# Will this change to a Trainium2 kernel pass its check?

The kernel runs 3 model parts in a row (gptneo, difft, gpt2xl) on the 8 cores of one Trainium2 chip. It is written with Tile and Bass and kept as a source tree under src/, which a build step joins into one file. The check builds it, runs it in the instruction-level simulator with the race detector on, and compares the outputs with a reference. The source before the change passes.

## The change

~~~diff
--- a/src/difft/enter.py
+++ b/src/difft/enter.py
@@ -4,16 +4,17 @@
 from src.common.world import ACT, ALU, AX
 from src.difft.config import CHUNKS, CUT, EPS, HEAD_GAIN, KT, PIECES, WIDTH
 from src.difft.plan import P
-def constants(k):
+def load(k):
     nc, a, ins = k.nc, k.arena, k.ins
     consts.averager(k, "d_mean", WIDTH)
     for n in ("cos", "sin"):
         nc.gpsimd.dma_start(out=a.new(f"d_{n}")[:], in_=ins[P + n][:, :].rearrange("(j p) e -> p j e", p=128))
-    gh, ghb = a.new("d_gh"), a.new("d_ghb")
-    nc.gpsimd.dma_start(out=ghb[:], in_=ins[P + "g_h"][:].partition_broadcast(128))
-    nc.vector.tensor_scalar(out=gh[:], in0=ghb[:], scalar1=HEAD_GAIN, scalar2=None, op0=ALU.mult)
-    lam, x, c = a.new("d_lam"), a.new("d_lamx"), a.new("d_cut")
-    nc.gpsimd.dma_start(out=lam[:].rearrange("p a e -> p (a e)"), in_=ins[P + "lam"][:, :].flatten().partition_broadcast(128))
+    nc.gpsimd.dma_start(out=a.new("d_ghb")[:], in_=ins[P + "g_h"][:].partition_broadcast(128))
+    nc.gpsimd.dma_start(out=a.new("d_lam")[:].rearrange("p a e -> p (a e)"), in_=ins[P + "lam"][:, :].flatten().partition_broadcast(128))
+def constants(k):
+    nc, a = k.nc, k.arena
+    nc.vector.tensor_scalar(out=a.new("d_gh")[:], in0=a.get("d_ghb")[:], scalar1=HEAD_GAIN, scalar2=None, op0=ALU.mult)
+    lam, x, c = a.get("d_lam"), a.new("d_lamx"), a.new("d_cut")
     pairs = lam[:].rearrange("p (a b) e -> p a b e", b=2)
     nc.vector.tensor_tensor(out=x[:], in0=pairs[:, :, 0, :], in1=pairs[:, :, 1, :], op=ALU.mult)
     nc.vector.tensor_reduce(out=c[:, 0:2], in_=x[:], axis=AX.X, op=ALU.add)
--- a/src/difft/plan.py
+++ b/src/difft/plan.py
@@ -7,15 +7,15 @@
 def every(stage):
     return tuple(f"d{s}.{stage}" for s in CHUNKS)
 TILES = {
-    "d_mean": ([128, 128], F32, "d.const", every("mid")),
+    "d_mean": ([128, 128], F32, "d.load", every("mid")),
     "d_gh": ([128, DV], F32, "d.const", every("attn")),
-    "d_ghb": ([128, DV], BF16, "d.const", "d.const"),
-    "d_lam": ([128, 4, DQ], BF16, "d.const", "d.const"),
+    "d_ghb": ([128, DV], BF16, "d.load", "d.const"),
+    "d_lam": ([128, 4, DQ], BF16, "d.load", "d.const"),
     "d_lamx": ([128, 2, DQ], F32, "d.const", "d.const"),
     "d_cut": ([128, 4], F32, "d.const", every("attn")),
-    "d_cos": ([128, 4, 48], BF16, "d.const", every("qkv")),
-    "d_sin": ([128, 4, 48], BF16, "d.const", every("qkv")),
-    "d_h": ([128, KT, 128], BF16, "dA.qkv", every("qkv"), 2),
+    "d_cos": ([128, 4, 48], BF16, "d.load", every("qkv")),
+    "d_sin": ([128, 4, 48], BF16, "d.load", every("qkv")),
+    "d_h": ([128, KT, 128], BF16, "dA.qkv", every("qkv")),
     "d_rope": ([128, 2, 384], F32, "dA.qkv", every("qkv")),
     "d_qk": ([128, 2 * PAIR, DQ], BF16, "dA.qkv", every("qkv"), 2),
     "d_qT": ([DQ, PAIR, 512], BF16, "dA.qkv", every("attn")),
--- a/src/gptneo/config.py
+++ b/src/gptneo/config.py
@@ -7,6 +7,6 @@
 CHUNKS = {"A": A, "B": B}
 PARTS = {"A": A.part("gA", 0, 2), "B": B.part("gB", 2, 2), "C": B.part("gC", 4, 1)}
 PIECES = 2
-NORM_PIECES = 1
+NORM_PIECES = 2
 WHOLE = {"A": "gA", "B": "gB", "C": "gB"}
 
--- a/src/gptneo/mlp.py
+++ b/src/gptneo/mlp.py
@@ -3,17 +3,20 @@
 from src.common.spread import gathered
 from src.common.world import ACT, F32
 from src.gptneo.config import KT, MT, NORM_PIECES, PARTS, PIECES, WHOLE
+AHEAD = 2
 def up(k, chunk):
     nc, a, n = k.nc, k.arena, chunk.name
     hid, w, b = a.new(f"{n}_hid"), k.w["g_wup"], k.vec["gptneo_b_up"]
     x = gathered(k, n, KT, NORM_PIECES)
-    for m in range(MT):
-        out = a.bank("mm", [128, 8, chunk.own], F32)
+    for m0 in range(0, MT, AHEAD):
+        ms = range(m0, m0 + AHEAD)
+        outs = [a.bank("mm", [128, 8, chunk.own], F32) for _ in ms]
         for lo, hi in ((0, KT // 2), (KT // 2, KT)):
-            chain(nc, out, [(w(kt)[:, m * 128 : (m + 1) * 128], x(kt)) for kt in range(lo, hi)], lo == 0, hi == KT)
-            if hi == KT:
-                nc.scalar.activation(out=hid[:, m, :, :], in_=out, func=ACT.Gelu_apprx_tanh, bias=b[:, m : m + 1], scale=1.0)
-            yield
+            for m, out in zip(ms, outs):
+                chain(nc, out, [(w(kt)[:, m * 128 : (m + 1) * 128], x(kt)) for kt in range(lo, hi)], lo == 0, hi == KT)
+                if hi == KT:
+                    nc.scalar.activation(out=hid[:, m, :, :], in_=out, func=ACT.Gelu_apprx_tanh, bias=b[:, m : m + 1], scale=1.0)
+                yield
 def down(k, part):
     a = k.arena
     chunk, own = PARTS[part]
--- a/src/gptneo/norm.py
+++ b/src/gptneo/norm.py
@@ -18,7 +18,7 @@
 def standard(k, chunk):
     for j in chunk.range:
         xn = k.arena.new(f"g_xn{j}")
-        on = "a" if j == chunk.range[-1] else "v"
+        on = "v" if j == chunk.first else "a"
         standardize(k, k.arena.get(f"g_x{j}")[:], xn[:], 128, WIDTH, EPS, on, xn[:])
         yield
 def run(k, chunk):
--- a/src/order.py
+++ b/src/order.py
@@ -1,10 +1,11 @@
 START = """
 +g_x01 +g_gb +g_wq +g_wk +g_wv +g_x234 +g_xown
+d.load
 gA.stat gA.norm
-gA.qkv*2 gA.attn*1 gB.stat*1 gA.qkv*1 gA.attn*1 gA.qkv*1 gB.stat*1 gA.qkv*2 gB.stat
+gA.qkv*2 gA.attn*1 gB.stat*1 gA.qkv*1 gA.attn*1 gB.stat*1 gA.qkv*1 gA.attn*1 gA.qkv*2 gB.stat
 +g_wo +g_wup
-vec.turn gA.attn*2 gB.norm*5 gA.attn*1 gB.norm*5 gA.attn gB.norm
-g.own
+vec.turn gA.attn*1 gB.norm*5 gA.attn*1 gB.norm*5 gA.attn gB.norm
+g.own d.const
 gA.wo
 """
 REST = """
@@ -12,23 +13,23 @@
 gB.qkv*2 gB.attn*1 gB.qkv*1 gA.mid*2 gB.attn*1 gB.qkv*1 gA.mid gB.qkv
 gB.attn*2 gA.up*2 gB.attn*1 gA.up*2 gB.attn*1 gA.up*2 gB.attn*1 gA.up*2 gB.attn
 +d_wqkv +d_wo +d_wgu
-gB.wo d.const
-gA.up*6 gB.mid*1 gA.up gB.mid*1 gA.down*1 gB.mid gA.down
+gB.wo
+gA.up*6 gB.mid*1 gA.up gB.mid*1 gA.down*1 gB.mid gA.down*1
++d_wdown
+gA.down
 gB.up*4 gA.fin*2 gB.up*2 gA.fin*1 gB.up*6 dA.qkv*1 gB.up*2 dA.qkv gB.up
-+d_wdown
-dA.attn*1 gB.down*1 gA.fin*1 dA.attn*1 gB.down*1
-+x_k
-gA.fin dA.attn*1 gB.down*1 dA.attn gB.down*1 dA.wo gB.down
++x_k +x_wqkv
+dA.attn*1 gB.down*1 gA.fin*1 dA.attn*1 gB.down*1 gA.fin dA.attn*1 gB.down*1 dA.attn gB.down*1 dA.wo gB.down
 gC.down*2 dA.mid*1 gC.down*1 dA.mid gC.down
-+x_wqkv
-gB.fin*2 x.cache*2 gB.fin*1 dA.up*2 gC.fin*2 dA.up gC.fin*1 dA.down
-x.cache*3 dB.qkv*2 dA.fin*1 dB.attn*1 dB.qkv dA.fin dB.attn*1 dC.qkv*1 dB.attn*1 dC.qkv gB.fin
-+x_wo x.bias
+gB.fin*2 x.cache*3 gB.fin*1 x.cache*4 dA.up*2 gC.fin*2 dA.up gC.fin*1 dA.down
++x_wo
+dB.qkv*2 dA.fin*1 dB.attn*1 dB.qkv dA.fin dB.attn*1 dC.qkv*1 dB.attn*1 dC.qkv gB.fin
+x.bias
 dC.attn*1 dB.attn*1 gC.fin x.qkv*1 dC.attn*1 dB.attn dC.attn*1
 +x_v
-dB.wo x.qkv dC.attn x.cache
+dB.wo x.qkv dC.attn
+dC.wo x.cache
 +x_wup
-dC.wo
 x.attn*2 dB.mid*1 x.attn*1 dB.mid x.attn*2 dC.mid*1 x.attn*1
 +x_wdown
 dC.mid x.attn
@@ -37,9 +38,8 @@
 dB.down
 x.up
 dC.down
-dB.fin
 x.down
-dC.fin
+dB.fin*1 dC.fin dB.fin
 x.fin
 """
 TEXTS = (START, REST)
--- a/src/stages.py
+++ b/src/stages.py
@@ -99,6 +99,8 @@
         head, what = name.split(".")
         if head == "vec":
             return once(lambda: (k.vec.turn(0), k.vec.turn(1)))
+        if name == "d.load":
+            return once(lambda: d_enter.load(k))
         if name == "d.const":
             return once(lambda: d_enter.constants(k))
         if head == "x":
~~~

## Review

The diff reorders src/order.py, moves the d constants' loads into a new step d.load, holds two mm banks in src/gptneo/mlp.py and interleaves gA.attn with gA.qkv differently. Nothing has been looked at yet. This look reads src/order.py, named in the diff: what is the complete old order, and what do the star counts and plus entries stand beside?

~~~text
$ cat -n src/order.py | sed -n '1,60p'
1	START = """
2	+g_x01 +g_gb +g_wq +g_wk +g_wv +g_x234 +g_xown
3	gA.stat gA.norm
4	gA.qkv*2 gA.attn*1 gB.stat*1 gA.qkv*1 gA.attn*1 gA.qkv*1 gB.stat*1 gA.qkv*2 gB.stat
5	+g_wo +g_wup
6	vec.turn gA.attn*2 gB.norm*5 gA.attn*1 gB.norm*5 gA.attn gB.norm
7	g.own
8	gA.wo
9	"""
10	REST = """
11	+g_wdown
12	gB.qkv*2 gB.attn*1 gB.qkv*1 gA.mid*2 gB.attn*1 gB.qkv*1 gA.mid gB.qkv
13	gB.attn*2 gA.up*2 gB.attn*1 gA.up*2 gB.attn*1 gA.up*2 gB.attn*1 gA.up*2 gB.attn
14	+d_wqkv +d_wo +d_wgu
15	gB.wo d.const
16	gA.up*6 gB.mid*1 gA.up gB.mid*1 gA.down*1 gB.mid gA.down
17	gB.up*4 gA.fin*2 gB.up*2 gA.fin*1 gB.up*6 dA.qkv*1 gB.up*2 dA.qkv gB.up
18	+d_wdown
19	dA.attn*1 gB.down*1 gA.fin*1 dA.attn*1 gB.down*1
20	+x_k
21	gA.fin dA.attn*1 gB.down*1 dA.attn gB.down*1 dA.wo gB.down
22	gC.down*2 dA.mid*1 gC.down*1 dA.mid gC.down
23	+x_wqkv
24	gB.fin*2 x.cache*2 gB.fin*1 dA.up*2 gC.fin*2 dA.up gC.fin*1 dA.down
25	x.cache*3 dB.qkv*2 dA.fin*1 dB.attn*1 dB.qkv dA.fin dB.attn*1 dC.qkv*1 dB.attn*1 dC.qkv gB.fin
26	+x_wo x.bias
27	dC.attn*1 dB.attn*1 gC.fin x.qkv*1 dC.attn*1 dB.attn dC.attn*1
28	+x_v
29	dB.wo x.qkv dC.attn x.cache
30	+x_wup
31	dC.wo
32	x.attn*2 dB.mid*1 x.attn*1 dB.mid x.attn*2 dC.mid*1 x.attn*1
33	+x_wdown
34	dC.mid x.attn
35	dB.up*3 x.wo dB.up
36	dC.up
37	dB.down
38	x.up
39	dC.down
40	dB.fin
41	x.down
42	dC.fin
43	x.fin
44	"""
45	TEXTS = (START, REST)
~~~

Lines 3 to 6 of src/order.py put the third gA.attn step after all gA.qkv steps; the diff puts it after four gA.qkv steps, with two more listed behind it. The stars likely count yields of a step's generator. Which files define qkv and attn for gptneo, and who defines a.bank and gathered, called in the diff?

~~~text
$ grep -rnE 'def |import.*(qkv|attention|pipeline)|qkv\.|attention\.' src/gptneo
src/gptneo/proj.py:6:def run(k, chunk):
src/gptneo/proj.py:11:def mid(k, chunk):
src/gptneo/norm.py:5:def load(k, ring, blocks):
src/gptneo/norm.py:9:def load_gains(k, ring):
src/gptneo/norm.py:13:def load_own(k):
src/gptneo/norm.py:18:def standard(k, chunk):
src/gptneo/norm.py:24:def run(k, chunk):
src/gptneo/norm.py:34:def residual(k):
src/gptneo/mlp.py:6:def up(k, chunk):
src/gptneo/mlp.py:17:def down(k, part):
src/gptneo/plan.py:47:def loads(stream, ins):
src/gptneo/finish.py:3:def run(k, part, enter):
src/gptneo/attention.py:6:def run(k, chunk):
src/gptneo/attention.py:10:    def scores(h, i):
src/gptneo/attention.py:21:    def turn(h, i, lo, nk, p):
src/gptneo/attention.py:28:    def mix(h, i, lo, nk, pT):
src/gptneo/qkv.py:4:def run(k, chunk):
~~~

The grep lists src/gptneo/attention.py with run at line 6 and scores, turn and mix below it, and src/gptneo/qkv.py with run at line 4; it shows no definition of a.bank or gathered there. What does each gA.attn step read, per head or block, and after which work does it yield?

~~~text
$ cat -n src/gptneo/attention.py | sed -n '1,60p'
1	from src.common.ctx import chain
2	from src.common.pipeline import rounds
3	from src.common.softmax import softmax_rows
4	from src.common.world import BF16, F32
5	from src.gptneo.config import DH, HEADS
6	def run(k, chunk):
7	    nc, a = k.nc, k.arena
8	    qT, kT, v, ident = (a.get(n) for n in ("g_qT", "g_kT", "g_v", "ident"))
9	    mixT = a.new(f"{chunk.name}_mixT")
10	    def scores(h, i):
11	        lo = max(0, i - 2)
12	        nk = i - lo + 1
13	        s = a.bank("at", [128, nk * 128], F32)
14	        nc.tensor.matmul(s, lhsT=qT[:, h, i * 128 : (i + 1) * 128], rhs=kT[:, h, lo * 128 : (i + 1) * 128], start=True, stop=False)
15	        if i >= 2:
16	            nc.tensor.matmul(s[:, :128], lhsT=ident[:], rhs=a.get("mask_far")[:], start=False, stop=False)
17	        nc.tensor.matmul(s[:, (nk - 1) * 128 :], lhsT=ident[:], rhs=a.get("mask_causal")[:], start=False, stop=True)
18	        p = a.new("g_p")[:, : nk * 128]
19	        softmax_rows(k, s, p, a.new("g_stat"))
20	        return lo, nk, p
21	    def turn(h, i, lo, nk, p):
22	        ps = a.bank("tp", [128, nk * 128], BF16)
23	        for b in range(nk):
24	            nc.tensor.transpose(ps[:, b * 128 : (b + 1) * 128], p[:, b * 128 : (b + 1) * 128], ident[:])
25	        pT = a.new("g_pT")[:, : nk * 128]
26	        k.evac(pT, ps, on="va"[h])
27	        return lo, nk, pT
28	    def mix(h, i, lo, nk, pT):
29	        m = a.bank("at", [128, 128], F32)
30	        chain(nc, m, [(v[:, lo + b, h * DH : (h + 1) * DH], pT[:, b * 128 : (b + 1) * 128]) for b in range(nk)])
31	        k.evac(mixT[:, h, :, i - chunk.first, :], m.rearrange("p (r t) -> p r t", r=8), on="a")
32	        return ()
33	    yield from rounds([(h, i) for h in range(HEADS) for i in chunk.range], scores, turn, mix)
~~~

The same grep named src/gptneo/qkv.py with run at line 4, the writer behind the gA.qkv steps that the diff regroups on line 4 of src/order.py. In what order does it produce the query, key and value tiles, and how many yields does it have?

~~~text
$ cat -n src/gptneo/qkv.py | sed -n '1,40p'
1	from src.common.ctx import chain
2	from src.common.world import F32
3	from src.gptneo.config import DH, HEADS, KT, SCALE
4	def run(k, chunk):
5	    nc, a = k.nc, k.arena
6	    hT = a.get("g_hT")
7	    for h in range(HEADS):
8	        for w, out, scale, on in (("g_wq", "g_qT", SCALE, "v"), ("g_wk", "g_kT", None, "a")):
9	            ps = a.bank("mm", [128, chunk.tokens], F32)
10	            chain(nc, ps, [(k.w[w](kt)[:, h * DH : (h + 1) * DH], hT[:, kt, chunk.span]) for kt in range(KT)])
11	            k.evac(a.get(out)[:, h, chunk.span], ps, scale=scale, on=on)
12	            yield
13	        for j in chunk.range if h == 0 else ():
14	            ps = a.bank("mm", [128, HEADS * DH], F32)
15	            chain(nc, ps, [(hT[:, kt, j * 128 : (j + 1) * 128], k.w["g_wv"](kt)) for kt in range(KT)])
16	            k.evac(a.get("g_v")[:, j, :], ps, on="a")
17	            yield
~~~

attention.py line 33 drives scores, turn and mix through rounds, imported on line 2 from src/common/pipeline.py. scores reads qT and kT of head h; qkv.py lines 7 to 17 write head 1 only after head 0 and its values. Which item does the third gA.attn step score: does rounds start a new item on each yield?

~~~text
$ cat -n src/common/pipeline.py | sed -n '1,30p'
1	def rounds(items, *steps):
2	    items = list(items)
3	    state = {}
4	    for n in range(len(items) + len(steps) - 1):
5	        for i, step in enumerate(steps):
6	            if 0 <= n - i < len(items):
7	                item = items[n - i]
8	                state[item] = step(*item, *state.get(item, ()))
9	        yield
~~~

pipeline.py lines 4 to 9 start item n on yield n, so the third gA.attn step scores the third pair of (head, block). qkv.py writes q and k of head 0, then one value block per yield, then head 1. How many blocks has chunk A and how many heads are there in src/gptneo/config.py, a file of the diff?

~~~text
$ cat -n src/gptneo/config.py | sed -n '1,14p'
1	from src.common.world import Chunk
2	WIDTH, KT = 2048, 16
3	HEADS, DH = 2, 128
4	HIDDEN, MT = 1024, 8
5	EPS, SCALE = 1e-05, 0.0884
6	A, B = Chunk("gA", 0, 2), Chunk("gB", 2, 3)
7	CHUNKS = {"A": A, "B": B}
8	PARTS = {"A": A.part("gA", 0, 2), "B": B.part("gB", 2, 2), "C": B.part("gC", 4, 1)}
9	PIECES = 2
10	NORM_PIECES = 1
11	WHOLE = {"A": "gA", "B": "gB", "C": "gB"}
~~~

config.py lines 3 and 6 give HEADS 2 and chunk A with first 0 and 2 blocks, so the third pair is (1, 0). The new order gives it after four gA.qkv yields: q0, k0, v0, v1. Where are g_qT and g_kT, read in attention.py line 14, placed, and who else writes them?

~~~text
$ grep -rnE '"g_qT"|"g_kT"|"g_v"|class Chunk|NORM_PIECES|def (take|once|advance|steps|parse|play|bank|new|get|gathered|emit)\b|next\(|split\("\*|partition\("\*|rsplit' src
src/stages.py:23:def once(f):
src/gptneo/proj.py:5:from src.gptneo.config import EPS, HEADS, KT, NORM_PIECES, PIECES
src/gptneo/proj.py:16:    norm.finish(Spread(k, n, chunk, KT, NORM_PIECES))
src/gptneo/config.py:10:NORM_PIECES = 1
src/gptneo/mlp.py:5:from src.gptneo.config import KT, MT, NORM_PIECES, PARTS, PIECES, WHOLE
src/gptneo/mlp.py:9:    x = gathered(k, n, KT, NORM_PIECES)
src/gptneo/plan.py:3:from src.gptneo.config import CHUNKS, DH, HEADS, HIDDEN, KT, MT, NORM_PIECES, PARTS, PIECES, WIDTH
src/gptneo/plan.py:14:    "g_qT": ([128, HEADS, 640], BF16, "gA.qkv", "gB.attn"),
src/gptneo/plan.py:15:    "g_kT": ([128, HEADS, 640], BF16, "gA.qkv", "gB.attn"),
src/gptneo/plan.py:16:    "g_v": ([128, 5, COLS], BF16, "gA.qkv", "gB.attn"),
src/gptneo/plan.py:39:    TILES |= spread.rows(n, c, KT, NORM_PIECES, f"{n}.mid", f"{n}.up")
src/gptneo/attention.py:8:    qT, kT, v, ident = (a.get(n) for n in ("g_qT", "g_kT", "g_v", "ident"))
src/gptneo/qkv.py:8:        for w, out, scale, on in (("g_wq", "g_qT", SCALE, "v"), ("g_wk", "g_kT", None, "a")):
src/gptneo/qkv.py:16:            k.evac(a.get("g_v")[:, j, :], ps, on="a")
src/common/world.py:12:class Chunk:
src/common/arena.py:70:    def new(self, name):
src/common/arena.py:75:    def get(self, name):
src/common/arena.py:77:    def bank(self, group, shape, dtype):
src/common/spread.py:15:    def new(self, piece):
src/common/spread.py:20:def gathered(k, name, tiles, pieces):
src/common/order.py:1:def parse(text):
src/common/order.py:5:            stage, _, n = word.partition("*")
src/common/order.py:8:def play(k, order, stages, live):
src/common/order.py:16:                    next(live[stage])
src/common/order.py:23:        assert g is None or next(g, "done") == "done", f"order: {stage} is not finished"
~~~

plan.py lines 14 and 15 give g_qT and g_kT from gA.qkv to gB.attn as tiles for both heads; qkv.py line 11 is the writer of the quoted names. src/common/arena.py line 70 and 77 define new and bank. How does the arena place tiles at the same bytes, hold mm banks for AHEAD, and check liveness against the order?

~~~text
$ cat -n src/common/arena.py | sed -n '1,80p'
1	import bisect
2	import math
3	import random
4	from concourse import mybir
5	from src.common.world import F32
6	ALIGN = 32
7	BANK = 2048
8	CAPACITY = 212_800
9	def size_of(shape, dtype, bufs):
10	    per = math.prod(shape[1:]) * mybir.dt.size(dtype)
11	    return (per + ALIGN - 1) // ALIGN * ALIGN * bufs
12	def place(rows, names):
13	    placed, out = [], {}
14	    for name in names:
15	        size, born, dies = rows[name]
16	        at = 0
17	        for off, end, b, d in placed:
18	            if b <= dies and born <= d:
19	                if off - at >= size:
20	                    break
21	                at = max(at, end)
22	        bisect.insort(placed, (at, at + size, born, dies))
23	        out[name] = at
24	    return out, max((p[1] for p in placed), default=0)
25	def pack(rows, limit=0, seeds=8, tries=1500):
26	    best = None
27	    for seed in range(1, seeds + 1):
28	        rng = random.Random(seed)
29	        names = sorted(rows, key=lambda n: ((rows[n][1] - rows[n][2]) * rng.uniform(0.7, 1.3), n))
30	        now = place(rows, names)
31	        for i in range(tries):
32	            best = now if best is None or now[1] < best[1] else best
33	            if best[1] <= limit:
34	                return best
35	            name = rng.choice([n for n in names if now[0][n] + rows[n][0] >= now[1] - BANK])
36	            at = names.index(name)
37	            trial = names[:at] + names[at + 1 :]
38	            trial.insert(rng.randrange(at + 1), name)
39	            then = place(rows, trial)
40	            if then[1] <= now[1] + 3000 * (1 - i / tries) * rng.random():
41	                names, now = trial, then
42	    return best
43	def spans(order):
44	    first, last = {"start": -1, "end": len(order)}, {"start": -1, "end": len(order)}
45	    for i, (stage, _) in enumerate(order):
46	        first.setdefault(stage, i)
47	        last[stage] = i
48	    return first, last
49	def rows_of(order, tables):
50	    first, last = spans(order)
51	    table, rows = {}, {}
52	    for part in tables:
53	        for name, (shape, dtype, born, dies, *rest) in part.items():
54	            assert name not in table, name
55	            bufs = rest[0] if rest else 1
56	            table[name] = (shape, dtype, bufs)
57	            end = max(last[d] for d in (dies if isinstance(dies, tuple) else (dies,)))
58	            rows[name] = (size_of(shape, dtype, bufs), first[born], end)
59	            assert first[born] <= end, name
60	    return table, rows
61	class Arena:
62	    def __init__(self, tc, order, tables, banks):
63	        self.tc, self.banks, self.last = tc, banks, {}
64	        self.table, rows = rows_of(order, tables)
65	        self.offsets, self.high = pack(rows, CAPACITY)
66	        assert self.high <= CAPACITY, f"arena: {self.high} bytes of {CAPACITY}"
67	    def open(self, stack):
68	        self.sb = stack.enter_context(self.tc.tile_pool(name="arena", bufs=1))
69	        self.ps = stack.enter_context(self.tc.psum_pool(name="banks", bufs=1))
70	    def new(self, name):
71	        shape, dtype, bufs = self.table[name]
72	        tile = self.sb.tile(list(shape), dtype, name=name, tag=name, bufs=bufs, offset=self.offsets[name])
73	        self.last[name] = tile
74	        return tile
75	    def get(self, name):
76	        return self.last[name] if name in self.last else self.new(name)
77	    def bank(self, group, shape, dtype):
78	        first, count, each = self.banks[group]
79	        flat = self.ps.tile([128, each * BANK // 4], F32, name=f"ps_{group}", tag=group, bufs=count, offset=first * BANK)
80	        if dtype != F32:
~~~

arena.py lines 49 to 60 give each tile a lifetime from the first entry of its birth stage to the last entry of its final stage, so g_qT is one live tile whose head 1 half only qkv.py writes later; nothing there tracks written bytes. How does the library treat a read of bytes that no instruction has written: a build refusal, a simulator error, or NaN fill?

~~~text
$ grep -rnE 'uninit|unwritten|never written|not written|read before|before.{0,12}writ|nan_fill|poison' lib/concourse
(library or docs, not printed)
~~~

The list shows memory filled with a poison pattern at allocation in bass_interp.py, and an option named check_uninitialized_reads at timeline_sim.py line 176, described near line 287 as also given to CoreSim. Where is that option read, what is its default, and does it raise on a read of an unwritten part of a tile?

~~~text
$ grep -rnE 'check_uninit|[Uu]ninitiali[sz]ed.{0,40}(read|SBUF|PSUM|memory)|require_finite|has NaN|nonfinite' lib/concourse
(library or docs, not printed)
~~~

The option appears in bass_interp_rust.pyi line 453 with default true, so such a read is likely reported, unless the build stops first. The diff's up holds two mm banks across yields; after gA.up*8 and gA.up*6 the fourth pair is open when gB.mid runs, likewise before dA.qkv. How many mm banks exist, and which stages take them?

~~~text
$ grep -rnE '\bbank\(|"mm"|banks|\bmm=|uninit|CoreSim|MultiCoreSim' src
src/gptneo/norm.py:28:        ps = a.bank(("tp", "at")[kt % 2], [128, chunk.tokens], BF16)
src/gptneo/norm.py:39:        ps = a.bank("tp", [128, 8, 80], BF16)
src/gptneo/mlp.py:11:        out = a.bank("mm", [128, 8, chunk.own], F32)
src/gptneo/attention.py:13:        s = a.bank("at", [128, nk * 128], F32)
src/gptneo/attention.py:22:        ps = a.bank("tp", [128, nk * 128], BF16)
src/gptneo/attention.py:29:        m = a.bank("at", [128, 128], F32)
src/gptneo/qkv.py:9:            ps = a.bank("mm", [128, chunk.tokens], F32)
src/gptneo/qkv.py:14:            ps = a.bank("mm", [128, HEADS * DH], F32)
src/schedule.py:15:BANKS = {"mm": (0, 3, 1), "at": (3, 3, 1), "tp": (6, 2, 1)}
src/common/partial.py:23:            ps = a.bank("mm", [128, each, n], F32)
src/common/arena.py:62:    def __init__(self, tc, order, tables, banks):
src/common/arena.py:63:        self.tc, self.banks, self.last = tc, banks, {}
src/common/arena.py:69:        self.ps = stack.enter_context(self.tc.psum_pool(name="banks", bufs=1))
src/common/arena.py:77:    def bank(self, group, shape, dtype):
src/common/arena.py:78:        first, count, each = self.banks[group]
src/common/colnorm.py:34:        ps = a.bank("at", [128, 2, nt], F32)
src/common/total.py:8:        ps = a.bank("mm", [128, per, own], F32)
src/common/rows.py:8:        ps = a.bank("tp", [own, n * 128], BF16)
src/common/vectors.py:22:        ps = k.arena.bank("tp", [128, 128], BF16)
src/difft/mlp.py:10:        gate, lift = a.bank("mm", [128, chunk.tokens], F32), a.bank("mm", [128, chunk.tokens], F32)
src/difft/attention.py:13:        s = a.bank("at", [128, nk], F32)
src/difft/attention.py:27:        pt = a.bank("tp", [128, (i + 1) * 128], BF16)
src/difft/attention.py:34:        m = a.bank("at", [128, DV], F32)
src/difft/attention.py:43:        mt = a.bank("tp", [DQ, PAIR, 128], BF16)
src/difft/qkv.py:26:        ps, pv = a.bank("mm", [128, 2 * PAIR * DQ], F32), a.bank("mm", [128, DV], F32)
src/difft/qkv.py:35:        pt = a.bank("tp", [DQ, 2 * PAIR, 128], BF16)
src/gpt2xl/norm.py:9:    ps = a.bank("tp", [128, KT, TOKENS], BF16)
src/gpt2xl/mlp.py:11:    ps = a.bank("mm", [TOKENS, COLS], F32)
src/gpt2xl/mlp.py:23:        ps = a.bank("mm", [n, TOKENS], F32)
src/gpt2xl/mlp.py:34:        ps = a.bank("mm", [n, (hi - lo) * TOKENS], F32)
src/gpt2xl/mlp.py:45:        ps = a.bank("mm", [128, n * TOKENS], F32)
src/gpt2xl/mlp.py:52:        ps = a.bank("mm", [TOKENS, 512], F32)
src/gpt2xl/enter.py:34:        ps = a.bank("mm", [TOKENS, 300], F32)
src/gpt2xl/attention.py:8:    ps = a.bank("tp", [128, 3, PAIRS, SEQS], BF16)
src/gpt2xl/attention.py:23:    st = a.bank("at", [128, 2, GROUPS], F32)
src/gpt2xl/attention.py:29:    new = a.bank("at", [GROUPS, 2], F32)
src/gpt2xl/attention.py:34:    ps = a.bank("tp", [GROUPS, 2, PAST], F32)
src/gpt2xl/attention.py:53:    ps = a.bank("tp", [PAST, 2, GROUPS], BF16)
src/gpt2xl/attention.py:58:    pn = a.bank("tp", [128, GROUPS], BF16)
src/gpt2xl/attention.py:61:    o = a.bank("at", [128, GROUPS, 2], F32)
(41 lines in all)
~~~

schedule.py line 15 gives mm three banks. In the new order gB.up stands at 14 yields, with both banks of its fourth pair open, when dA.qkv finishes; difft/qkv.py line 26 takes two mm banks at once. How many steps does dA.qkv have, and where are those two banks evacuated relative to its yields?

~~~text
$ cat -n src/difft/qkv.py | sed -n '1,50p'
1	from src.common.ctx import chain
2	from src.common.pipeline import rounds
3	from src.common.world import ALU, BF16, F32
4	from src.difft.config import CHUNKS, DQ, DV, KT, PAIR, PIECES, SCALE
5	def rotate(k, qk, ps, j):
6	    nc, a = k.nc, k.arena
7	    r = a.new("d_rope")
8	    halves = ps.rearrange("p (s e) -> p s e", e=48)
9	    for i, table in enumerate(("d_cos", "d_sin")):
10	        t = a.get(table)[:, j, :].unsqueeze(1).to_broadcast([128, 8, 48])
11	        nc.vector.tensor_tensor(out=r[:, i, :].rearrange("p (s e) -> p s e", e=48), in0=halves, in1=t, op=ALU.mult)
12	    v = r[:].rearrange("p i (s h e) -> p i s h e", h=2, e=48)
13	    out = qk[:].rearrange("p s (h e) -> p s h e", h=2)
14	    nc.vector.tensor_tensor(out=out[:, :, 0, :], in0=v[:, 0, :, 0, :], in1=v[:, 1, :, 1, :], op=ALU.subtract)
15	    nc.vector.tensor_tensor(out=out[:, :, 1, :], in0=v[:, 0, :, 1, :], in1=v[:, 1, :, 0, :], op=ALU.add)
16	def run(k, letter):
17	    nc, a, chunk = k.nc, k.arena, CHUNKS[letter]
18	    w, qT, kT, v = (k.w["d_wqkv"], *(a.get(x) for x in ("d_qT", "d_kT", "d_v")))
19	    pieces = PIECES[letter]
20	    per = KT // pieces
21	    def project(j):
22	        h = a.new("d_h")
23	        for i in range(pieces):
24	            every = a.get(f"{chunk.name}1_all{i}")[:].rearrange("p r m (j t) -> p j m r t", j=chunk.blocks)
25	            k.evac(h[:, i * per : (i + 1) * per, :].rearrange("p m (r t) -> p m r t", r=8), every[:, j - chunk.first], on="va"[i])
26	        ps, pv = a.bank("mm", [128, 2 * PAIR * DQ], F32), a.bank("mm", [128, DV], F32)
27	        chain(nc, ps, [(h[:, kt, :], w(kt)[:, : 2 * PAIR * DQ]) for kt in range(KT)])
28	        chain(nc, pv, [(h[:, kt, :], w(kt)[:, 2 * PAIR * DQ :]) for kt in range(KT)])
29	        k.evac(v[:, j, :], pv, on="a")
30	        qk = a.new("d_qk")
31	        rotate(k, qk, ps, j)
32	        return (qk,)
33	    def turn(j, qk):
34	        blk = slice(j * 128, (j + 1) * 128)
35	        pt = a.bank("tp", [DQ, 2 * PAIR, 128], BF16)
36	        for s in range(2 * PAIR):
37	            nc.tensor.transpose(pt[:, s, :], qk[:, s, :], a.get("ident")[:])
38	        k.evac(qT[:, :, blk], pt[:, :PAIR, :], scale=SCALE, on="v")
39	        k.evac(kT[:, :, blk], pt[:, PAIR:, :], on="a")
40	        return ()
41	    yield from rounds([(j,) for j in chunk.range], project, turn)
~~~

difft/qkv.py lines 26 to 32 take and empty both mm banks within one step and line 41 adds a turn step; those lines do not show how many blocks dA has, so whether gB.up's open pair meets a second projection stays open. What does the check report for the changed kernel, given that gA.attn scores head 1 before q and k of head 1 are issued?

## Verdict

1. The change puts the third gA.attn step after 2+1+1 = 4 gA.qkv steps; src/order.py line 4 had all 6 issued before it.
2. HEADS is 2 and chunk A has 2 blocks (gptneo/config.py lines 3, 6). gptneo/qkv.py lines 7 to 17 yield q0, k0, v0, v1, q1, k1, so after four steps q and k of head 1 are unwritten.
3. pipeline.py lines 4 to 9 start item n on step n. attention.py line 33 lists (0,0), (0,1), (1,0), (1,1). The third step scores (1,0), and line 14 reads g_qT and g_kT of head 1.
4. Before, program order put the writes first. Now the read is issued before the writes of q and k of head 1. The tiles are born at gA.qkv (plan.py lines 14, 15). This fires. The library's option check_uninitialized_reads defaults to true, so the simulator likely reports it as a bad read rather than NaN.
5. mm has three banks (schedule.py line 15) and up now holds two. dA.qkv ends while gB.up stands at 4+2+6+2 = 14 steps with two open; difft/qkv.py line 26 takes two. This may block if dA has more than one block. Its count was not read; one is likely, leaving turn on tp. Open, weighed as less likely.
6. Open too: arena capacity after d.load moves births early, the single d_h buffer, the earlier weight loads and NORM_PIECES 2. No line read shows these failing.

Forecast: bad read.

## The check

~~~text
tile_stack_gptneo_difft_gpt2xl.py: 45 modules, 1526 lines
E   concourse.bass_interp.WorkerFailure: Worker process crashed during simulation: 1 (exit code 1), 2 (exit code 1), 3 (exit code 1), 4 (exit code 1), 5 (exit code 1), 6 (exit code 1), 7 (exit code 1), 8 (exit code 1)
E   Worker 1 raised RuntimeError: Attempt to read data for sbuf tensor g_qT_355 (id: 46) accessed memory that's potentially conflicting with
E     - g_xn1_250 (debug: Some(OpDebugInfo(OpDebugInfoData { op_name: None, tensorizer_id: None, filename: Some("tile_stack_gptneo_difft_gpt2xl.py"), lineno: Some(111), bass_funcname: Some("common_arena__Arena.new"), kernel_name: Some("test_tile_stack_gptneo_difft_gpt2xl:timed_kernel/gA.stat"), 
E    [len(self.mem_ids) = 387]
E   caused by RuntimeError: in instruction I-5917: OpDebugInfo(OpDebugInfoData { op_name: None, tensorizer_id: None, filename: Some("tile_stack_gptneo_difft_gpt2xl.py"), lineno: Some(1161), bass_funcname: Some("gptneo_attention__run.<locals>.scores"), kernel_name: Some("test_tile_stack_gptneo_difft_gpt2xl:timed_kernel/gA.attn"), 
E   (The other workers' errors are in this exception's `raised`, and on stderr.)
1 failed
~~~

## Finding the cause

The run raised the forecast bad read: the gA.attn scores instruction read g_qT over bytes last written as g_xn1, a tile of gA.stat. The grep named src/common/order.py with parse, play and an assertion at line 23 on unfinished stages. Does play accept two consecutive starred entries of one stage, and must the last one carry no star?

~~~text
$ cat -n src/common/order.py | sed -n '1,30p'
1	def parse(text):
2	    out = []
3	    for line in text.strip().split("\n"):
4	        for word in line.split("#")[0].split():
5	            stage, _, n = word.partition("*")
6	            out.append((stage, int(n) if n else None))
7	    return out
8	def play(k, order, stages, live):
9	    for stage, n in order:
10	        with k.nc.named_scope(stage.lstrip("+")):
11	            if stage not in live:
12	                live[stage] = stages(stage)
13	            count = 0
14	            while n is None or count < n:
15	                try:
16	                    next(live[stage])
17	                except StopIteration:
18	                    live[stage] = None
19	                    break
20	                count += 1
21	def finished(live):
22	    for stage, g in live.items():
23	        assert g is None or next(g, "done") == "done", f"order: {stage} is not finished"
~~~

play accepts consecutive starred entries, taking one generator step per count, and finished accepts a stage whose next call returns done, so a final gA.qkv star entry needs no bare entry behind it. The patch moves the third gA.attn step behind the last two gA.qkv steps, on the same order line. Does the check then pass?

The message names a scores read of g_qT in gA.attn over bytes last written as g_xn1. In src/order.py line 5 of the changed tree the third gA.attn step follows 2+1+1 = 4 gA.qkv steps. gptneo/qkv.py lines 7 to 17 make these q0, k0, v0 and v1; q and k of head 1 come only with the following gA.qkv*2. pipeline.py lines 4 to 9 and attention.py line 33 make the third step score (1, 0), so line 14 of attention.py reads head 1 of g_qT before its write is issued, and the old bytes of g_xn1 are still there. The regrouped gA.qkv and gA.attn line of the diff set it off; the old order had all six steps first.

~~~diff
--- a/src/order.py
+++ b/src/order.py
@@ -2,7 +2,7 @@
 +g_x01 +g_gb +g_wq +g_wk +g_wv +g_x234 +g_xown
 d.load
 gA.stat gA.norm
-gA.qkv*2 gA.attn*1 gB.stat*1 gA.qkv*1 gA.attn*1 gB.stat*1 gA.qkv*1 gA.attn*1 gA.qkv*2 gB.stat
+gA.qkv*2 gA.attn*1 gB.stat*1 gA.qkv*1 gA.attn*1 gB.stat*1 gA.qkv*1 gA.qkv*2 gA.attn*1 gB.stat
 +g_wo +g_wup
 vec.turn gA.attn*1 gB.norm*5 gA.attn*1 gB.norm*5 gA.attn gB.norm
 g.own d.const
~~~

The read of g_qT now follows the writes of q and k of head 1, so this error goes. The check likely passes; the arena's capacity was already met in the last run.

~~~text
tile_stack_gptneo_difft_gpt2xl.py: 45 modules, 1526 lines
Relative error of output 0 in the simulator: 4.204e-03
Relative error of output 1 in the simulator: 5.961e-03
Relative error of output 2 in the simulator: 7.247e-03
1 passed
~~~

## Why

The changed src/order.py puts the third gA.attn step after four gA.qkv steps. By src/gptneo/qkv.py these four issue q and k of head 0 and two value blocks; q and k of head 1 come in the next two. By src/common/pipeline.py the third attention step scores item (1, 0), so src/gptneo/attention.py line 14 reads head 1 of g_qT before its write is issued. The failed run names scores, g_qT and g_xn1 from gA.stat, though not the head. Moving only that attention step behind the last two gA.qkv steps made the check pass, which bears the mechanism out.

In these runs the third gA.attn step failed when issued before q and k of its head, and held when issued after them, as in the source before the change and in the version that passed.

Read before the verdict: src/order.py:1-60, src/gptneo/attention.py:1-60, src/gptneo/qkv.py:1-40, src/common/pipeline.py:1-30, src/gptneo/config.py:1-14, src/common/arena.py:1-80, src/difft/qkv.py:1-50.
